# Will this change to a Trainium2 kernel pass its check?

The kernel runs 3 model parts in a row (ditxl, bertb, codegen350) on the 8 cores of one Trainium2 chip. It is written with Tile and Bass and kept as a source tree under src/, which a build step joins into one file. The check builds it, runs it in the instruction-level simulator with the race detector on, and compares the outputs with a reference. The source before the change passes.

## The change

~~~diff
--- a/src/bertb/layer.py
+++ b/src/bertb/layer.py
@@ -4,7 +4,7 @@
 from src.bertb import attn, loads, mlp, proj, qkv
 from src.codegen350 import loads as codegen, prep
 AF = mybir.ActivationFunctionType
-SENDS = 14
+SENDS = 13
 PE = "S0 S1 S2 S3 T0 S4 T1 S5 T2 X0 T3 T4 T5 X1"
 DVE = "S0 S1 S2 T0 S3 T1 S4 T2 S5 T3 X0 T4 T5 X1"
 def run(c):
@@ -17,11 +17,13 @@
     qkv.residual(c)
     proj.pool(c)
     mlp.dit_send(c)
-    mlp.pool(c)
+    mlp.rstd_pool(c, 0)
+    c.pool.wait_ge(c.s.tx, SENDS * c.pool.remote_dma_broadcast_local_sem_inc)
+    prep.clear(c)
+    mlp.rstd_pool(c, 1)
+    mlp.x_send(c)
     prep.turn(c, c.pool, 0, c.s.ct_pool)
     prep.twice(c)
-    c.pool.wait_ge(c.s.tx, SENDS * c.pool.remote_dma_broadcast_local_sem_inc)
-    prep.clear(c)
     qkv.pe(c)
     warm(c, 8, c.a["bw_qkv"][:, 0, 0, 0:512])
     steps(c, PE, {"S": attn.scores_pe, "T": attn.turn_pe, "X": attn.mix_pe})
--- a/src/bertb/mlp.py
+++ b/src/bertb/mlp.py
@@ -60,14 +60,12 @@
     norms.shift_scale(c.nc, a["bxn"][:], a["by"][:], a["bmv"][:, 0:1], a["brstd"][:]).then_inc(s.bd_dve, 1)
     v.wait_ge(s.bd_pe, 2)
     v.tensor_copy(a["bxT3"][:], a.bank16(0)[:, 0 : KT * MY_T]).then_inc(s.bd_dve, 1)
-def pool(c):
-    a, s, g = c.a, c.s, c.pool
-    g.wait_ge(s.bd_dve, 1)
-    norms.rstd(c, a["brstd"][:], a["bmv"][:, 1:2], EPS).then_inc(s.b_pool, 1)
-    g.wait_ge(s.bd_dve, 3)
-    norms.rstd(c, a["brstd"][:], a["bmv"][:, 1:2], EPS).then_inc(s.b_pool, 1)
-    g.wait_ge(s.bd_dve, 5)
-    exchange.gather(c, a["bxT3_all"][:], a["bxT3"][:], s.rx_x3)
+def rstd_pool(c, n):
+    c.pool.wait_ge(c.s.bd_dve, 2 * n + 1)
+    norms.rstd(c, c.a["brstd"][:], c.a["bmv"][:, 1:2], EPS).then_inc(c.s.b_pool, 1)
+def x_send(c):
+    c.pool.wait_ge(c.s.bd_dve, 5)
+    exchange.gather(c, c.a["bxT3_all"][:], c.a["bxT3"][:], c.s.rx_x3)
 def dit_send(c):
     for i in parts("down"):
         c.pool.wait_ge(*landed(c, i))
--- a/src/codegen350/loads.py
+++ b/src/codegen350/loads.py
@@ -1,5 +1,5 @@
 from src.bertb.mlp import y_all
-from src.common.exchange import PER_SHARED
+from src.common.exchange import PER_SEND, PER_SHARED
 from src.common.stream import issue, issue_parts, names
 from src.bertb.loads import AT as EARLY, LOADS as BEFORE
 from src.codegen350.config import B, I, J, PARTS
@@ -29,6 +29,7 @@
     cache(c, "k", a["ck"], x["codegen350_k_past"])
     issue(c, AT["bd"], a["cbd"][:], x["codegen350_b_down"][:].partition_broadcast(B))
 def late(c):
+    c.sp.wait_ge(c.s.rx_x3, PER_SEND)
     issue_parts(c, AT, "down", 2, c.a["cw_down"][:], c.x["codegen350_w_down"][:, :].rearrange("(k p) c -> p k c", p=128))
     for i in (0, 1):
         src = c.x["codegen350_w_o"][:, :].rearrange("(h e) c -> e h c", h=2)
~~~

## Review

The change moves a wait on c.s.tx and prep.clear between two rstd steps, lowers SENDS from 14 to 13, and adds a wait on rx_x3 in late. What does layer.py run, in what order, around these lines?

~~~text
$ cat -n src/bertb/layer.py | sed -n '1,70p'
1	from concourse import mybir
2	from src.common.blocks import preload, warm
3	from src.common.order import steps
4	from src.bertb import attn, loads, mlp, proj, qkv
5	from src.codegen350 import loads as codegen, prep
6	AF = mybir.ActivationFunctionType
7	SENDS = 14
8	PE = "S0 S1 S2 S3 T0 S4 T1 S5 T2 X0 T3 T4 T5 X1"
9	DVE = "S0 S1 S2 T0 S3 T1 S4 T2 S5 T3 X0 T4 T5 X1"
10	def run(c):
11	    loads.vectors(c)
12	    qkv.values_sp(c)
13	    loads.late(c)
14	    codegen.run(c)
15	    codegen.late(c)
16	    qkv.pool(c)
17	    qkv.residual(c)
18	    proj.pool(c)
19	    mlp.dit_send(c)
20	    mlp.pool(c)
21	    prep.turn(c, c.pool, 0, c.s.ct_pool)
22	    prep.twice(c)
23	    c.pool.wait_ge(c.s.tx, SENDS * c.pool.remote_dma_broadcast_local_sem_inc)
24	    prep.clear(c)
25	    qkv.pe(c)
26	    warm(c, 8, c.a["bw_qkv"][:, 0, 0, 0:512])
27	    steps(c, PE, {"S": attn.scores_pe, "T": attn.turn_pe, "X": attn.mix_pe})
28	    proj.pe(c)
29	    mlp.up_pe(c)
30	    mlp.down_pe(c)
31	    mlp.columns_pe(c)
32	    prep.keys_pe(c, range(prep.FILLS))
33	    preload(c, AF.Exp)
34	    for m in range(6):
35	        attn.exp_act(c, m)
36	    preload(c, AF.Gelu_apprx_tanh)
37	    mlp.up_act(c)
38	    prep.keys_out(c, (0, 1, 2, 3, 4, 5, 6, 8, 10))
39	    qkv.dve(c)
40	    steps(c, DVE, {"S": attn.max_dve, "T": attn.turn_dve, "X": attn.mix_dve})
41	    proj.dve(c)
42	    mlp.up_dve(c)
43	    prep.turn(c, c.dve, 1, c.s.ct_dve)
44	    mlp.dve(c)
45	    prep.keys_out(c, prep.ON_DVE)
~~~

The lines show layer.py placing prep.clear after the tx wait. Hazard: tx met by other sends. The wait on c.s.tx is for SENDS times remote_dma_broadcast_local_sem_inc, so the places that send matter. Which lines of src/ use tx, PER_SEND, rx_x3, gather or remote_dma?

~~~text
$ grep -rnE '\btx\b|PER_SEND|PER_SHARED|rx_x3|gather\(|remote_dma|SENDS' src
src/ditxl/proj.py:19:    c.pe.wait_ge(s.rx_mix, 2 * exchange.PER_SEND)
src/ditxl/proj.py:87:        exchange.gather(c, c.a["dh2_all"][:, :, at], c.a["dh2T"][:, at], rx)
src/ditxl/layer.py:9:SENDS = 10
src/ditxl/layer.py:38:    c.pool.wait_ge(c.s.tx, SENDS * c.pool.remote_dma_broadcast_local_sem_inc)
src/ditxl/mlp.py:26:        c.pe.wait_ge(rx, exchange.PER_SEND)
src/ditxl/mlp.py:88:    c.pe.wait_ge((c.s.rx_rs0, c.s.rx_rs1, c.s.rx_rs2)[i], exchange.PER_SEND)
src/ditxl/mod.py:46:    exchange.gather(c, c.a["dmod_all"][:], c.a["dmod_part"][:, 0:18], c.s.rx_mod)
src/ditxl/mod.py:58:    v.wait_ge(rx, exchange.PER_SEND)
src/ditxl/mod.py:72:    exchange.gather(c, c.a["dmod_all2"][:], c.a["dmod_part"][:, 18:54], c.s.rx_mod2)
src/schedule.py:7:from src.common.exchange import PER_SEND, PER_SHARED
src/schedule.py:17:    with section(c, "bertb", late=[(c.s.rx_y, PER_SHARED, "dy_dram"), (c.s.rx_x3, PER_SEND, "bxT3_all")]):
src/schedule.py:19:    with section(c, "codegen350", late=[(c.s.rx_y1, PER_SHARED, "by_dram")]):
src/common/exchange.py:1:PER_SEND = 16
src/common/exchange.py:2:PER_SHARED = 32
src/common/exchange.py:4:    return c.pool.remote_dma_broadcast_einops(out, src, rx, c.s.tx, **how)
src/common/exchange.py:5:def gather(c, out, src, rx):
src/bertb/layer.py:7:SENDS = 14
src/bertb/layer.py:23:    c.pool.wait_ge(c.s.tx, SENDS * c.pool.remote_dma_broadcast_local_sem_inc)
src/bertb/mlp.py:70:    exchange.gather(c, a["bxT3_all"][:], a["bxT3"][:], s.rx_x3)
src/bertb/mlp.py:76:    c.pool.wait_ge(c.s.rx_x3, exchange.PER_SEND)
src/bertb/attn.py:10:        c.pe.wait_ge(c.s.rx_k, exchange.PER_SEND)
src/bertb/loads.py:1:from src.common.exchange import PER_SEND
src/bertb/loads.py:16:    c.sp.wait_ge(c.s.rx_h2c, PER_SEND)
src/bertb/qkv.py:61:    exchange.gather(c, a["bkT_all"][:], a["bkT"][:], s.rx_k)
src/bertb/qkv.py:72:    c.sp.wait_ge(c.s.rx_k, exchange.PER_SEND)
src/bertb/qkv.py:73:    c.sp.wait_ge(c.s.rx_v, exchange.PER_SHARED)
src/codegen350/layer.py:6:SENDS = 17
src/codegen350/layer.py:13:    c.pool.wait_ge(c.s.tx, SENDS * c.pool.remote_dma_broadcast_local_sem_inc)
src/codegen350/mlp.py:47:    c.pe.wait_ge(c.s.rx_part, exchange.PER_SEND)
src/codegen350/mlp.py:64:    v.wait_ge(s.rx_sum, exchange.PER_SEND)
src/codegen350/mlp.py:72:    exchange.gather(c, c.a["call"][:], c.a["cslice"][:], c.s.rx_sum)
src/codegen350/mlp.py:74:    c.pool.wait_ge(c.s.rx_sum, exchange.PER_SEND)
src/codegen350/loads.py:2:from src.common.exchange import PER_SHARED
src/codegen350/loads.py:39:    c.sp.wait_ge(c.s.rx_y1, PER_SHARED)
src/codegen350/qkv.py:2:from src.common.exchange import PER_SEND
src/codegen350/qkv.py:13:    engine.wait_ge(c.s.rx_x3, PER_SEND)
~~~

The diff splits mlp.pool into rstd_pool and x_send. How do the DVE, PE and Pool functions of src/bertb/mlp.py wait on and signal bd_dve, b_pool and bd_pe?

~~~text
$ cat -n src/bertb/mlp.py | sed -n '1,80p'
1	from concourse import mybir
2	from src.common import exchange, norms
3	from src.common.arena import BF
4	from src.common.blocks import by_tiles, transposes
5	from src.common.stream import landed
6	from src.bertb import proj
7	from src.bertb.config import D, EPS, HM, KT, MY_T, T
8	from src.bertb.loads import AT, parts
9	from src.ditxl import mlp as ditxl
10	from src.ditxl.loads import AT as DIT
11	ALU, AF = mybir.AluOpType, mybir.ActivationFunctionType
12	WIDE = 8 * MY_T
13	OUT = ((6, slice(0, MY_T)), (7, slice(64, 64 + MY_T)))
14	def hidden(m):
15	    return slice(512 * (m // 4) + m % 4, 512 * (m // 4) + 512, 4)
16	def up_pe(c):
17	    for i in parts("up"):
18	        c.pe.wait_ge(*landed(c, i))
19	    c.pe.wait_ge(c.s.bp_dve, 5)
20	    for i in range(3):
21	        outs = [c.a.bank(3 + i)[:, MY_T * m : MY_T * m + MY_T] for m in range(8)]
22	        w = lambda m, k: c.a["bw_up"][:, k, hidden(8 * i + m)]
23	        by_tiles(c.nc, outs, w, lambda m, k: c.a["bx1T"][:, MY_T * k : MY_T * k + MY_T], KT).then_inc(c.s.bu_pe, 1)
24	def up_dve(c):
25	    c.dve.wait_ge(*landed(c, DIT["bup"]))
26	    for i in range(3):
27	        c.dve.wait_ge(c.s.bu_pe, i + 1)
28	        bias = c.a["bup_cols"][:, 8 * i : 8 * i + 8].unsqueeze(2).to_broadcast([128, 8, MY_T])
29	        ps = c.a.bank(3 + i)[:, 0:WIDE]
30	        c.dve.tensor_tensor(ps.rearrange("p (m t) -> p m t", m=8), ps.rearrange("p (m t) -> p m t", m=8), bias, ALU.add).then_inc(c.s.bu_dve, 1)
31	def up_act(c):
32	    for i in range(3):
33	        c.act.wait_ge(c.s.bu_dve, i + 1)
34	        c.act.activation(c.a["bhidT"][:, WIDE * i : WIDE * i + WIDE], c.a.bank(3 + i)[:, 0:WIDE], AF.Gelu_apprx_tanh).then_inc(c.s.bu_act, 1)
35	def down_pe(c):
36	    for i in parts("down"):
37	        c.pe.wait_ge(*landed(c, i))
38	    c.pe.wait_ge(c.s.bu_act, 3)
39	    lhsTs = [c.a["bhidT"][:, MY_T * m : MY_T * m + MY_T] for m in range(HM)]
40	    proj.two_chunks(c, lhsTs, [c.a["bw_down"][:, m, :] for m in range(HM)], OUT).then_inc(c.s.bd_pe, 1)
41	def columns_pe(c):
42	    c.pe.wait_ge(c.s.bd_dve, 4)
43	    ins = [c.a["bxn"][:, 128 * k : 128 * k + 128] for k in range(KT)]
44	    transposes(c.nc, c.a.bank16(0)[:, 0 : KT * MY_T], ins, c.a["id_b"]).then_inc(c.s.bd_pe, 1)
45	def dve(c):
46	    a, s, v = c.a, c.s, c.dve
47	    v.wait_ge(s.bd_pe, 1)
48	    v.wait_ge(s.b_pool, 4)
49	    proj.add_rows(c, OUT, s.bd_dve, 1)
50	    for n in ("bgm", "bbm"):
51	        v.wait_ge(*landed(c, AT[n]))
52	    v.drain()
53	    v.scalar_tensor_tensor(a["bt"][:], a["bx1"][:], a["bmv"][:, 0:1], a["bgm"][:], op0=ALU.subtract, op1=ALU.mult)
54	    v.wait_ge(s.b_pool, 5)
55	    v.drain()
56	    v.scalar_tensor_tensor(a["by"][:], a["bt"][:], a["brstd"][:], a["bbm"][:], op0=ALU.mult, op1=ALU.add).then_inc(s.bd_dve, 1)
57	    v.drain()
58	    norms.stats(c.nc, a["by"][:], 256, a["bst"][:], a["bmv"][:], again=(0,)).then_inc(s.bd_dve, 1)
59	    v.wait_ge(s.b_pool, 6)
60	    norms.shift_scale(c.nc, a["bxn"][:], a["by"][:], a["bmv"][:, 0:1], a["brstd"][:]).then_inc(s.bd_dve, 1)
61	    v.wait_ge(s.bd_pe, 2)
62	    v.tensor_copy(a["bxT3"][:], a.bank16(0)[:, 0 : KT * MY_T]).then_inc(s.bd_dve, 1)
63	def pool(c):
64	    a, s, g = c.a, c.s, c.pool
65	    g.wait_ge(s.bd_dve, 1)
66	    norms.rstd(c, a["brstd"][:], a["bmv"][:, 1:2], EPS).then_inc(s.b_pool, 1)
67	    g.wait_ge(s.bd_dve, 3)
68	    norms.rstd(c, a["brstd"][:], a["bmv"][:, 1:2], EPS).then_inc(s.b_pool, 1)
69	    g.wait_ge(s.bd_dve, 5)
70	    exchange.gather(c, a["bxT3_all"][:], a["bxT3"][:], s.rx_x3)
71	def dit_send(c):
72	    for i in parts("down"):
73	        c.pool.wait_ge(*landed(c, i))
74	    ditxl.y_send(c)
75	def y_send(c):
76	    c.pool.wait_ge(c.s.rx_x3, exchange.PER_SEND)
77	    exchange.gather_rows(c, y_all(c)[:, :], c.a["by"][:], c.s.rx_y1)
78	def y_all(c):
79	    return c.a.dram("by_dram", (T, D), BF)
~~~

The first looks did not show what prep.clear clears. Hazard: a clear placed before the last x_send may zero a semaphore that still has waits or increments. What do clear, turn, twice and keys_pe do?

~~~text
$ cat -n src/codegen350/prep.py | sed -n '1,80p'
1	from concourse import mybir
2	from src.common.blocks import transposes
3	from src.common.stream import landed
4	from src.codegen350.config import J, TURNED
5	from src.codegen350.loads import AT
6	ALU = mybir.AluOpType
7	FILLS = TURNED // 8
8	BANKS = (1, 2, 3, 4)
9	ON_DVE = (7, 9, 11)
10	def turn(c, engine, which, sem):
11	    a = c.a
12	    for n in ("cos", "sin", "wk" if which else "wq"):
13	        engine.wait_ge(*landed(c, AT[n]))
14	    engine.wait_ge(c.s.bu_pe, 3)
15	    w = a["cw"][:, which].rearrange("p k (h e) -> p (k h) e", h=2)[:, :, 0:32].rearrange("p n (i two) -> p n i two", two=2)
16	    even, odd = w[:, :, :, 0], w[:, :, :, 1]
17	    cos, sin = (a[t][:].unsqueeze(1).to_broadcast([128, 16, 16]) for t in ("ccos", "csin"))
18	    t = a["crot"][:, :, 16 * which : 16 * which + 16]
19	    for i, (x, y) in enumerate(((even, cos), (odd, sin), (odd, cos), (even, sin))):
20	        engine.tensor_tensor(t[:, i], x, y, ALU.mult)
21	    engine.drain()
22	    engine.tensor_tensor(even, t[:, 0], t[:, 1], ALU.subtract)
23	    engine.tensor_tensor(odd, t[:, 2], t[:, 3], ALU.add).then_inc(sem, 1)
24	def twice(c):
25	    c.pool.drain()
26	    for h in (0, 1):
27	        for s in (0, 1):
28	            last = c.pool.tensor_copy(c.a["cwq2"][:, h, :, 64 * s : 64 * s + 64], c.a["cw"][:, 0, :, 64 * h : 64 * h + 64])
29	    last.then_inc(c.s.ct_pool, 1)
30	def clear(c):
31	    for t in ("cqb", "cpb", "cprod"):
32	        last = c.pool.memset(c.a[t][:], 0.0)
33	    last.then_inc(c.s.ct_pool, 1)
34	def done_with(c, n):
35	    return (c.s.ck_dve, ON_DVE.index(n) + 1) if n in ON_DVE else (c.s.ck_act, n + 1 - sum(m < n for m in ON_DVE))
36	def two(n):
37	    return 2 * n, 2 * n + 1
38	def keys_pe(c, fills):
39	    for n in fills:
40	        if n == 0:
41	            c.pe.wait_ge(c.s.bu_act, 3)
42	        if n % 3 == 0:
43	            for j in range(J):
44	                c.pe.wait_ge(*landed(c, AT[f"k{n // 3}{j}"]))
45	        if n >= 4:
46	            c.pe.wait_ge(*done_with(c, n - 4))
47	        ins = [c.a["ck"][:, i, h, 128 * pair : 128 * pair + 128] for i in two(n) for h in (0, 1) for pair in (0, 1)]
48	        transposes(c.nc, c.a.bank16(BANKS[n % 4]), ins, c.a["id_b"]).then_inc(c.s.ck_pe, 1)
49	def keys_out(c, fills):
50	    for n in fills:
51	        on_dve = n in ON_DVE
52	        (c.dve if on_dve else c.act).wait_ge(c.s.ck_pe, n + 1)
53	        out = c.a["ckT"][:, 8 * n : 8 * n + 8, :].rearrange("p u s -> p (u s)")
54	        (c.dve.tensor_copy if on_dve else c.act.copy)(out, c.a.bank16(BANKS[n % 4])).then_inc(c.s.ck_dve if on_dve else c.s.ck_act, 1)
~~~

prep.py lines 31 to 33 show clear zeroing cqb, cpb and cprod. The first looks showed schedule.py lines 17 and 19 naming rx_y, rx_x3 and rx_y1 as late entries. How does schedule.py build the sections?

~~~text
$ cat -n src/schedule.py | sed -n '1,70p'
1	from src.bertb import layer as bertb
2	from src.bertb.plan import PLAN as BERTB
3	from src.codegen350 import layer as codegen350
4	from src.codegen350.plan import PLAN as CODEGEN350
5	from src.common import consts
6	from src.common.arena import Arena
7	from src.common.exchange import PER_SEND, PER_SHARED
8	from src.common.order import Ctx, section
9	from src.ditxl import layer as ditxl
10	from src.ditxl.plan import PLAN as DITXL
11	def program(tc, ins, outs):
12	    nc = tc.nc
13	    a = Arena(nc, [consts.PLAN, DITXL, BERTB, CODEGEN350])
14	    c = Ctx(tc, a, ins)
15	    with section(c, "ditxl"):
16	        ditxl.run(c)
17	    with section(c, "bertb", late=[(c.s.rx_y, PER_SHARED, "dy_dram"), (c.s.rx_x3, PER_SEND, "bxT3_all")]):
18	        bertb.run(c)
19	    with section(c, "codegen350", late=[(c.s.rx_y1, PER_SHARED, "by_dram")]):
20	        codegen350.run(c)
21	    y, by_owner = outs[0], a.made["dy_dram"][:, :].rearrange("(r h i) d -> h r i d", r=8, h=2)
22	    with tc.If(nc.sync.partition_id() == 0):
23	        for half, lo in ((0, 384), (1, 0)):
24	            nc.sync.dma_start(out=y[lo : lo + 384, :].rearrange("(r i) d -> r i d", i=48), in_=by_owner[half])
25	        nc.sync.dma_start(out=outs[1][:, :], in_=a.made["by_dram"][:, :])
26	    nc.sync.dma_start(out=outs[2][:, :], in_=a["cy"][:])
~~~

The schedule lines named src/codegen350/plan.py as the memory plan. Hazard: cqb, cpb and cprod may lie on bytes of tiles still live before the last two bertb steps. Where are they placed?

~~~text
$ cat -n src/codegen350/plan.py | sed -n '1,80p'
1	from src.codegen350.config import B, D, GROUPS, HM, I, J, KT, TURNED
2	from src.common.arena import BF, F32
3	PLAN = {
4	    "r1": [[("ckT", (128, TURNED, 128), BF), ("crot", (128, 4, 32, 16), F32), ("cwq2", (128, 2, KT, 128), BF)]],
5	    "r2": [[("ck", (128, I, 2, 256), BF)]],
6	    "r3": [[("cw", (128, 3, KT, 128), BF), ("ccos", (128, 16), BF), ("csin", (128, 16), BF)]],
7	    "r4": [[("bxT3_stays", (128, 2304), BF), ("crows", (B, 768), BF), ("cbd", (B, D), BF)]],
8	    "r5": [[("cw_up", (128, KT, 512), BF), ("cw_down", (128, HM, D), BF), ("cw_o", (128, 2, D), BF)]],
9	    "r6": [[("cv", (128, I, 2, 256), BF)]],
10	    "act": [[
11	        ("dy_on_its_way", (128, 1152), BF),
12	        ("chT", (128, KT, B), BF), 
13	        ("cqb", (128, 2, J, I, 2), BF), ("cprod", (128, J, 2, I), F32), ("cs", (128, GROUPS, 4), F32),
14	        ("cnmax", (GROUPS, J), F32), ("cnew", (GROUPS, J), F32), ("csum", (GROUPS, J), F32), ("crinv", (GROUPS, J), F32),
15	        ("cp", (GROUPS, 4, J, 32), BF), ("cpb", (128, 2, 2, J, GROUPS), BF), ("cnew_rows", (GROUPS, J, I), F32),
16	        ("cnew_v", (128, B), F32), ("cvn", (128, B), F32), ("cmixT", (128, 2, B), BF), ("chidT", (128, HM, B), BF), ("cpart", (B, 8, 128), BF),
17	        ("crecv", (B, 8, 128), BF), ("cslice", (B, 128), F32), ("call", (B, 8, 128), F32), 
18	        ("cx", (B, D), F32), ("cy", (B, D), BF),
19	    ]],
20	}
~~~

The schedule lines named src/bertb/plan.py as well. Hazard: the bytes of cqb, cpb and cprod may be those of a bertb tile. Which bertb tiles lie where, bxT3, bxn, by, bt and brstd among them?

~~~text
$ cat -n src/bertb/plan.py | sed -n '1,80p'
1	from src.common.arena import BF, F32
2	from src.bertb.config import D, E, HEADS, HM, KT, MY_T
3	VECTORS = ("bbv", "bbo", "bga", "bba", "bbd", "bgm", "bbm")
4	PLAN = {
5	    "r1": [[("bw_up", (128, KT, HM * 128), BF)]],
6	    "r2": [[("bw_qkv", (128, 3, KT, D), BF)]],
7	    "r3": [[("bw_o", (128, KT, D), BF)]],
8	    "r4": [[("bxT3_all", (128, 8, KT * MY_T), BF)]],
9	    "r6": [[("bw_down", (128, HM, D), BF)]],
10	    "kt": [[
11	        ("bkT_all", (128, 8, KT * MY_T), BF), ("bv_all", (128, 3, HEADS, E + 1), BF),
12	        ("bp", (128, 6, 384), BF), ("bpT", (128, 6, 384), BF), ("bmix", (MY_T, D), BF),
13	    ]],
14	    "act": [[
15	        ("dy_stays", (128, 1152), BF),
16	        ("bxT", (128, KT * MY_T), BF), ("bqT", (128, KT, 64), BF), ("bkT", (128, KT * MY_T), BF), ("bv", (MY_T, HEADS, E + 1), BF),
17	        ("bnmax", (128, 6), F32), ("brinv", (MY_T, HEADS), F32), ("bmixT", (128, KT * MY_T), BF),
18	        ("bx1", (MY_T, D), F32), ("bt", (MY_T, D), F32), ("bxn", (MY_T, D), BF), ("bx1T", (128, KT * MY_T), BF), ("bhidT", (128, HM * MY_T), BF),
19	        ("bst", (MY_T, 24), F32), ("bmv", (MY_T, 2), F32), ("brstd", (MY_T, 1), F32),
20	        *((n, (MY_T, D), BF) for n in VECTORS),
21	        ("by", (MY_T, D), BF), ("bxT3", (128, KT * MY_T), BF),
22	    ]],
23	}
~~~

The schedule lines took the class Arena from src/common/arena.py, which decides how the plans become addresses. How are offsets computed, and does the arena check overlaps or used tiles?

~~~text
$ cat -n src/common/arena.py | sed -n '1,80p'
1	from concourse import mybir
2	BF, F32 = mybir.dt.bfloat16, mybir.dt.float32
3	SIZE = {BF: 2, F32: 4}
4	BANK = 512
5	FIRST = 16512
6	SIZES = {"const": 8192, "r1": 36864, "r2": 27648, "r3": 9216, "r4": 20736, "r5": 21888, "r6": 36864, "act": 30720, "kt": 20480}
7	REGIONS, _at = {}, FIRST
8	for _name, _bytes in SIZES.items():
9	    REGIONS[_name] = (_at, _bytes)
10	    _at += _bytes
11	class Arena:
12	    def __init__(self, nc, plans):
13	        self.nc, self.where, self.made, self.used = nc, {}, {}, {}
14	        for plan in plans:
15	            for region, tenants in plan.items():
16	                base, size = REGIONS[region]
17	                for tenant in tenants:
18	                    at = 0
19	                    for name, shape, dtype in tenant:
20	                        assert name not in self.where, name
21	                        self.where[name] = (base + at, shape, dtype)
22	                        n = SIZE[dtype]
23	                        for d in shape[1:]:
24	                            n *= d
25	                        at += -(-n // 32) * 32
26	                    assert at <= size, (region, [t[0] for t in tenant], at, size)
27	        slab = nc.alloc_sbuf_tensor("arena", [128, sum(SIZES.values()) // 2], BF)
28	        assert nc.sbuf_base <= FIRST + sum(SIZES.values()) + 32, (nc.sbuf_base, slab)
29	        self.psum = nc.alloc_psum_tensor("psum", [128, 8 * BANK], F32)
30	    def __getitem__(self, name):
31	        if name not in self.made:
32	            offset, shape, dtype = self.where[name]
33	            self.made[name] = self.nc.alloc_sbuf_tensor_at(name, list(shape), dtype, offset=offset)
34	        self.used[name] = self.made[name]
35	        return self.made[name]
36	    def dram(self, name, shape, dtype):
37	        if name not in self.made:
38	            self.made[name] = self.nc.dram_tensor(name, list(shape), dtype, addr_space="Shared")
39	        self.used[name] = self.made[name]
40	        return self.made[name]
41	    def bank(self, i, n=1):
42	        return self.psum[:, i * BANK : (i + n) * BANK]
43	    def bank16(self, i, n=1):
44	        return self.bank(i, n).bitcast(BF)
~~~

Placing act tiles needs sizes. What are B, D, GROUPS, I, J, KT, HM, TURNED, HEADS, E?

~~~text
$ grep -rnE = src/codegen350/config.py
1:B, D, HEADS, E = 96, 1024, 16, 64
2:HALF = 48
3:J, I = 4, 24
4:PARTS = 4
5:PAST = 128
6:SCALE = 0.125
7:EPS = 1e-5
8:KT = D // 128
9:XT = 6
10:HM = 4
11:GROUPS = 2 * I
12:TURNED = 2 * GROUPS
13:COL_G, COL_B, COL_UP = 87, 95, 103
14:CORES = ("core_a", "core_b", "hbm")
15:SHARD = {
~~~

The plans gave shapes of act tiles in symbols, and codegen350's config is one part of them. What sizes do MY_T, KT, D, E, HEADS and HM have in bertb's config?

~~~text
$ grep -rnE = src/bertb/config.py
1:T, D, HEADS, E = 384, 768, 12, 64
2:SCALE = 0.125
3:EPS = 1e-5
4:KT = D // 128
5:MY_T = T // 8
6:CHUNK = 384
7:HM = 3072 // 128
8:COL_GA, COL_BA, COL_Q, COL_K = 63, 69, 75, 81
~~~

With KT=6 and MY_T=48 in bertb, bx1 starts at act 2304+576+768+576+1568+32+64+576=6464 and ends at 9536; with KT=8 in codegen350, cpb starts at 2304+1536+768+768+768+4*32+1024=7296. The bytes overlap. Sends counted before the tx wait matter too: the earlier grep showed qkv.py in bertb gathering bkT and making sp wait on rx_k and rx_v. What do qkv.pool and values_sp send and wait for?

~~~text
$ cat -n src/bertb/qkv.py | sed -n '40,95p'
40	    turned(0, 2)
41	def dve(c):
42	    a, s, v = c.a, c.s, c.dve
43	    v.wait_ge(s.bq_pe, 1)
44	    v.tensor_copy(a["bxT"][:], a.bank16(0)[:, 0 : KT * MY_T]).then_inc(s.bq_dve, 1)
45	    v.wait_ge(s.bq_pe, 2)
46	    v.tensor_tensor(tiles(a["bkT"][:]), tiles(a.bank(1)[:, 0 : KT * MY_T]), columns(c, COL_K, KT), ALU.add).then_inc(s.bq_dve, 1)
47	    v.wait_ge(*landed(c, AT["bbv"]))
48	    for n in (0, 1):
49	        v.wait_ge(s.bq_pe, 3 + n)
50	        at = slice(CHUNK * n, CHUNK * n + CHUNK)
51	        ps, bias = (t.rearrange("p (h e) -> p h e", e=E) for t in (a.bank(3 + n)[0:MY_T, 0:CHUNK], a["bbv"][:, at]))
52	        v.tensor_tensor(a["bv"][:, 6 * n : 6 * n + 6, 0:E], ps, bias, ALU.add).then_inc(s.bq_dve, 1)
53	    v.wait_ge(s.bq_pe, 5)
54	    v.wait_ge(s.b_pool, 1)
55	    v.scalar_tensor_tensor(a["bqT"][:, :, 0:MY_T], tiles(a.bank(2)[:, 0 : KT * MY_T]), SCALE, columns(c, COL_Q, KT), op0=ALU.mult, op1=ALU.add).then_inc(s.bq_dve, 1)
56	def pool(c):
57	    a, s, g = c.a, c.s, c.pool
58	    g.memset(a["bqT"][:], 0.0)
59	    g.memset(a["bv"][:, :, E : E + 1], 1.0).then_inc(s.b_pool, 1)
60	    g.wait_ge(s.bq_dve, 2)
61	    exchange.gather(c, a["bkT_all"][:], a["bkT"][:], s.rx_k)
62	    g.wait_ge(s.bq_dve, 4)
63	    g.wait_ge(s.b_pool, 1)
64	    exchange.gather_rows(c, v_all(c)[:, :], a["bv"][:].rearrange("p h e -> p (h e)"), s.rx_v)
65	def residual(c):
66	    a, g, s = c.a, c.pool, c.s
67	    for n in ("bbo", "bga", "bba", "bbd"):
68	        g.wait_ge(*landed(c, AT[n]))
69	    g.tensor_tensor(a["bt"][:], a["bba"][:], a["bbd"][:], ALU.add)
70	    g.tensor_tensor(a["bx1"][:], a["dy"][0:MY_T, 0:D], a["bbo"][:], ALU.add).then_inc(s.b_pool, 1)
71	def values_sp(c):
72	    c.sp.wait_ge(c.s.rx_k, exchange.PER_SEND)
73	    c.sp.wait_ge(c.s.rx_v, exchange.PER_SHARED)
74	    c.sp.dma_start(out=c.a["bv_all"][:], in_=v_all(c)[:, :].rearrange("(s p) (h e) -> p s h e", p=128, h=HEADS)).then_inc(c.s.bv_in, 16)
~~~

bertb/qkv.py line 61 sends bkT and line 64 sends bv, two tx counts. mlp.py line 49 calls proj.add_rows with bd_dve. Which instruction there carries the first bd_dve increment, and what does proj.pool do?

~~~text
$ cat -n src/bertb/proj.py | sed -n '1,75p'
1	from concourse import mybir
2	from src.common import norms
3	from src.common.blocks import transposes, warm
4	from src.common.stream import landed
5	from src.bertb.config import CHUNK, COL_BA, COL_GA, EPS, KT, MY_T
6	from src.bertb.loads import AT, parts
7	ALU = mybir.AluOpType
8	HALF = 3 * MY_T
9	OUT = ((7, slice(0, MY_T)), (0, slice(64, 64 + MY_T)))
10	def at(n):
11	    return slice(CHUNK * n, CHUNK * n + CHUNK)
12	def two_chunks(c, lhsTs, rhss, outs):
13	    n_k = len(lhsTs)
14	    for k, (l, r) in enumerate(zip(lhsTs, rhss)):
15	        for n in (0, 1):
16	            bank, rows = outs[n]
17	            last = c.pe.matmul(c.a.bank(bank)[rows, 0:CHUNK], l, r[:, at(n)], start=k == 0, stop=k == n_k - 1)
18	    return last
19	def pe(c):
20	    a, s = c.a, c.s
21	    for half in (0, 1):
22	        c.pe.wait_ge(s.bm_dve, half + 1)
23	        ins = [a["bmix"][:, 128 * k : 128 * k + 128] for k in range(3 * half, 3 * half + 3)]
24	        transposes(c.nc, a.bank16(5 + half)[:, 0:HALF], ins, a["id_b"]).then_inc(s.bp_pe, 1)
25	    for i in parts("o"):
26	        c.pe.wait_ge(*landed(c, i))
27	    c.pe.wait_ge(s.bp_dve, 2)
28	    lhsTs = [a["bmixT"][:, MY_T * k : MY_T * k + MY_T] for k in range(KT)]
29	    two_chunks(c, lhsTs, [a["bw_o"][:, k, :] for k in range(KT)], OUT).then_inc(s.bp_pe, 1)
30	    for i in parts("up"):
31	        c.pe.wait_ge(*landed(c, i))
32	    warm(c, 12, a["bw_up"][:, 0, 0:512], bank=2)
33	    c.pe.wait_ge(s.bp_dve, 4)
34	    transposes(c.nc, a.bank16(1)[:, 0 : KT * MY_T], [a["bxn"][:, 128 * k : 128 * k + 128] for k in range(KT)], a["id_b"]).then_inc(s.bp_pe, 1)
35	def add_rows(c, outs, sem, count):
36	    v, a = c.dve, c.a
37	    for n in (0, 1):
38	        bank, rows = outs[n]
39	        v.tensor_tensor(a["bx1"][:, at(n)], a.bank(bank)[rows, 0:CHUNK], a["bx1"][:, at(n)], ALU.add)
40	    v.drain()
41	    norms.stats(c.nc, a["bx1"][:], CHUNK, a["bst"][:], a["bmv"][:]).then_inc(sem, count)
42	def dve(c):
43	    a, s, v = c.a, c.s, c.dve
44	    for half in (0, 1):
45	        v.wait_ge(s.bp_pe, half + 1)
46	        v.tensor_copy(a["bmixT"][:, HALF * half : HALF * half + HALF], a.bank16(5 + half)[:, 0:HALF]).then_inc(s.bp_dve, 1)
47	    v.wait_ge(s.bp_pe, 3)
48	    v.wait_ge(s.b_pool, 2)
49	    add_rows(c, OUT, s.bp_dve, 1)
50	    v.wait_ge(s.b_pool, 3)
51	    norms.shift_scale(c.nc, a["bxn"][:], a["bx1"][:], a["bmv"][:, 0:1], a["brstd"][:]).then_inc(s.bp_dve, 1)
52	    v.wait_ge(s.bp_pe, 4)
53	    for k in range(KT):
54	        t = slice(MY_T * k, MY_T * k + MY_T)
55	        g, b = (a["cols"][:, col + k : col + k + 1] for col in (COL_GA, COL_BA))
56	        last = v.tensor_scalar(a["bx1T"][:, t], a.bank16(1)[:, t], g, b, op0=ALU.mult, op1=ALU.add)
57	    last.then_inc(s.bp_dve, 1)
58	def pool(c):
59	    g, a, s = c.pool, c.a, c.s
60	    g.wait_ge(s.bp_dve, 3)
61	    norms.rstd(c, a["brstd"][:], a["bmv"][:, 1:2], EPS).then_inc(s.b_pool, 1)
62	    g.wait_ge(s.bp_dve, 4)
63	    g.drain()
64	    norms.shift_scale_on(g, a["bx1"][:], a["bx1"][:], a["bmv"][:, 0:1], a["brstd"][:])
65	    for other, op in (("bga", ALU.mult), ("bt", ALU.add)):
66	        g.drain()
67	        last = g.tensor_tensor(a["bx1"][:], a["bx1"][:], a[other][:], op)
68	    last.then_inc(s.b_pool, 1)
~~~

proj.py line 41 puts the first bd_dve increment on the stats, ahead of mlp.py line 53. Does the unordered memset of cpb over bx1 make the changed kernel fail?

## Verdict

1. The change runs prep.clear on Pool after rstd_pool(c, 0), where it used to follow the bd_dve wait of 5.
2. clear zeroes cqb, cprod and cpb. In act, bx1 covers 6464 to 9536, and cpb starts at 7296 and spans 2*2*4*48*2 = 1536 bytes, to 8832. On the 48 partitions of bx1, all bytes of cpb lie on it.
3. DVE reads bx1 at mlp.py line 53, after the stats (proj.py line 41) that bring bd_dve to 1. Before, the memset followed bd_dve 5, whose last four increments (lines 56 to 62) come after that read. Now Pool has waited for bd_dve 1, which precedes it. DVE's wait for b_pool 5 is on line 54, after the read. The tx wait concerns sends, not DVE.
4. tx: SENDS 10 in ditxl, then bkT, bv and dit_send make 13; x_send follows, so the count is right. cqb (3840 to 4608) and cprod (to 5376) lie on bkT and bv, whose sends it covers.
5. Step 3 weighs most: the memset of cpb and the read of bx1 race.

Forecast: data race.

## The check

~~~text
tile_stack_ditxl_bertb_codegen350.py: 37 modules, 1683 lines
E   concourse.bass_interp.WorkerRaceCondition: Worker process crashed during simulation: 1 (exit code 1), 2 (exit code 1), 3 (exit code 1), 4 (exit code 1), 5 (exit code 1), 6 (exit code 1), 7 (exit code 1), 8 (exit code 1)
E   Worker 1 raised bass_rust.RaceCondition: Single-core race (core 0)
E   WRITE(timed_kernel/cpb_1840) without proper synchronization with prior op READ(timed_kernel/bx1_1810) which is DVE instruction #172, but this WRITE is only synchronized with DVE instructions through #171.
E   Prior Instruction I-2588 : DVE TensorScalarPtr out=[dt.float32@timed_kernel/bt_1808_set:[[768, 48], [1, 768]]] in=[dt.float32@timed_kernel/bx1_1810_set:[[768, 48], [1, 768]], dt.float32@timed_kernel/bmv_1814_set:[[2, 48], [1, 1]], dt.bfloat16@timed_kernel/bgm_1675_set:[[768, 48], [1, 768]]] op0=AluOpType.subtract reverse0=False op1=AluOpType.mult reverse1=False apply_transpose=False is_tensor_scalar_addr=False is_scalar_tensor_tensor=True is_tensor_tensor_scan=False negate_second_output=False  layer=timed_kernel
E   Current Instruction I-1841 :  PL Memset out=[dt.bfloat16@timed_kernel/cpb_1840_set:[[768, 128], [1, 768]]] mode=Const constant=0  layer=timed_kernel
E   Prior READ AP: PhysicalAccessPattern(ap=[[768, 48], [1, 768]], offset=0, dtype=dt.float32, dynamic_ap_info=None, memref='timed_kernel/bx1_1810', memsetref='timed_kernel/bx1_1810_set', shape_register=None, bass_ap=None)
E   Current WRITE AP: PhysicalAccessPattern(ap=[[768, 128], [1, 768]], offset=0, dtype=dt.bfloat16, dynamic_ap_info=None, memref='timed_kernel/cpb_1840', memsetref='timed_kernel/cpb_1840_set', shape_register=None, bass_ap=None)
E   Shadow view of prior READ:1353
E   Shadow view of current WRITE:1868
E   Prior Instruction Traceback:
E     File "test_sim_stack_ditxl_bertb_codegen350.py", line 1161, in test_tile_stack_ditxl_bertb_codegen350
E       _rtest()
E     File "test_sim_stack_ditxl_bertb_codegen350.py", line 867, in test_tile_stack_ditxl_bertb_codegen350
E       _ret = tile_stack_ditxl_bertb_codegen350_kernel(tc, ins, outs)
E     File "src/main.py:7, in tile_stack_ditxl_bertb_codegen350_kernel
E       schedule__program(tc, ins, outs)
E     File "src/schedule.py:18, in schedule__program
E       bertb_layer__run(c)
E     File "src/bertb/layer.py:46, in bertb_layer__run
E       bertb_mlp__dve(c)
E     File "src/bertb/mlp.py:53, in bertb_mlp__dve
E       v.scalar_tensor_tensor(a["bt"][:], a["bx1"][:], a["bmv"][:, 0:1], a["bgm"][:], op0=bertb_mlp__ALU.subtract, op1=bertb_mlp__ALU.mult)
E   Current Instruction Traceback:
E     File "test_sim_stack_ditxl_bertb_codegen350.py", line 1161, in test_tile_stack_ditxl_bertb_codegen350
E       _rtest()
E     File "test_sim_stack_ditxl_bertb_codegen350.py", line 867, in test_tile_stack_ditxl_bertb_codegen350
E       _ret = tile_stack_ditxl_bertb_codegen350_kernel(tc, ins, outs)
E     File "src/main.py:7, in tile_stack_ditxl_bertb_codegen350_kernel
E       schedule__program(tc, ins, outs)
E     File "src/schedule.py:18, in schedule__program
E       bertb_layer__run(c)
E     File "src/bertb/layer.py:22, in bertb_layer__run
E       codegen350_prep__clear(c)
E     File "src/codegen350/prep.py:32, in codegen350_prep__clear
E       last = c.pool.memset(c.a[t][:], 0.0)
E   caused by RuntimeError: in instruction I-1841: OpDebugInfo(OpDebugInfoData { op_name: None, tensorizer_id: None, filename: Some("tile_stack_ditxl_bertb_codegen350.py"), lineno: Some(823), bass_funcname: Some("codegen350_prep__clear"), kernel_name: Some("test_tile_stack_ditxl_bertb_codegen350:timed_kernel"), 
E   (The other workers' errors are in this exception's `raised`, and on stderr.)
1 failed
~~~

## Finding the cause

The run answered yes: a race, with Pool's memset of cpb at prep.py line 32 unordered against DVE's read of bx1 at mlp.py line 53. Does a section with done wait on the listed end semaphores?

~~~text
$ cat -n docs/trainium-docs/programming-models/02-tile.md | sed -n '116,165p'
(library or docs, not printed)
~~~

The verdict output showed one pair, cpb against bx1, from worker 1. Other workers raised as well, and their messages may name other pairs. Which WRITE or READ lines does check.log hold?

~~~text
$ grep -rnE 'without proper synchronization|Worker [0-9] raised|SemaphoreRace|PsumBankConflict' check.log
510:E   Worker 1 raised bass_rust.RaceCondition: Single-core race (core 0)
511:E   WRITE(timed_kernel/cpb_1840) without proper synchronization with prior op READ(timed_kernel/bx1_1810) which is DVE instruction #172, but this WRITE is only synchronized with DVE instructions through #171.
~~~

The verdict output printed layer.py line 22 for prep.clear in the changed kernel. How do the lines around prep.clear read in the changed layer.py?

~~~text
$ cat -n src/bertb/layer.py | sed -n '10,48p'
10	def run(c):
11	    loads.vectors(c)
12	    qkv.values_sp(c)
13	    loads.late(c)
14	    codegen.run(c)
15	    codegen.late(c)
16	    qkv.pool(c)
17	    qkv.residual(c)
18	    proj.pool(c)
19	    mlp.dit_send(c)
20	    mlp.rstd_pool(c, 0)
21	    c.pool.wait_ge(c.s.tx, SENDS * c.pool.remote_dma_broadcast_local_sem_inc)
22	    prep.clear(c)
23	    mlp.rstd_pool(c, 1)
24	    mlp.x_send(c)
25	    prep.turn(c, c.pool, 0, c.s.ct_pool)
26	    prep.twice(c)
27	    qkv.pe(c)
28	    warm(c, 8, c.a["bw_qkv"][:, 0, 0, 0:512])
29	    steps(c, PE, {"S": attn.scores_pe, "T": attn.turn_pe, "X": attn.mix_pe})
30	    proj.pe(c)
31	    mlp.up_pe(c)
32	    mlp.down_pe(c)
33	    mlp.columns_pe(c)
34	    prep.keys_pe(c, range(prep.FILLS))
35	    preload(c, AF.Exp)
36	    for m in range(6):
37	        attn.exp_act(c, m)
38	    preload(c, AF.Gelu_apprx_tanh)
39	    mlp.up_act(c)
40	    prep.keys_out(c, (0, 1, 2, 3, 4, 5, 6, 8, 10))
41	    qkv.dve(c)
42	    steps(c, DVE, {"S": attn.max_dve, "T": attn.turn_dve, "X": attn.mix_dve})
43	    proj.dve(c)
44	    mlp.up_dve(c)
45	    prep.turn(c, c.dve, 1, c.s.ct_dve)
46	    mlp.dve(c)
47	    prep.keys_out(c, prep.ON_DVE)
~~~

check.log names one pair, cpb and bx1, in the message of worker 1, the only one it holds. Does a wait for bd_dve 2 ahead of prep.clear order the two?

The message names Pool's memset of cpb (prep.py line 32, called from layer.py line 22) and DVE's read of bx1 (mlp.py line 53). Both lie in the act region: bx1 at 6464 to 9536, cpb at 7296 to 8832. The change moved prep.clear up, from after the wait for bd_dve 5 to after rstd_pool(c, 0), whose wait is for bd_dve 1, and the tx wait. That count comes from the stats at proj.py line 41, before the read, so nothing makes Pool wait for line 53. The tx wait only concerns sends. DVE adds the second bd_dve count at line 56, after line 53 and the drain on line 55, so a wait for 2 orders the memset after the read.

~~~diff
--- a/src/bertb/layer.py
+++ b/src/bertb/layer.py
@@ -19,6 +19,7 @@
     mlp.dit_send(c)
     mlp.rstd_pool(c, 0)
     c.pool.wait_ge(c.s.tx, SENDS * c.pool.remote_dma_broadcast_local_sem_inc)
+    c.pool.wait_ge(c.s.bd_dve, 2)
     prep.clear(c)
     mlp.rstd_pool(c, 1)
     mlp.x_send(c)
~~~

The check likely passes. DVE needs b_pool 5 for the second count, and Pool has given it in rstd_pool(c, 0) before the new wait, so no cycle arises. The clear still runs ahead of rstd_pool(c, 1), beside DVE's stats of by.

~~~text
tile_stack_ditxl_bertb_codegen350.py: 37 modules, 1684 lines
Relative error of output 0 in the simulator: 2.482e-03
Relative error of output 1 in the simulator: 4.500e-03
Relative error of output 2 in the simulator: 6.053e-03
1 passed
~~~

## Why

By src/codegen350/plan.py and src/bertb/plan.py, cpb and bx1 share bytes of the region act. The change moved prep.clear, in which Pool zeroes cpb, from after the wait for bd_dve 5 to after rstd_pool(c, 0), which waits for bd_dve 1. DVE gives that count with the stats in add_rows, before src/bertb/mlp.py line 53 reads bx1; its wait for b_pool 5 follows the read. The first run raised RaceCondition on this pair. With only a wait for bd_dve 2 added ahead of prep.clear, the check passed; DVE gives count 2 at line 56, after the read and a drain.

In these runs, clearing cpb failed when the highest bd_dve count Pool had waited for was given before DVE's last read of bx1, and held when it was given after.

Read before the verdict: src/bertb/layer.py:1-70, src/bertb/mlp.py:1-80, src/codegen350/prep.py:1-80, src/schedule.py:1-70, src/codegen350/plan.py:1-80, src/bertb/plan.py:1-80, src/common/arena.py:1-80, src/bertb/qkv.py:40-95, src/bertb/proj.py:1-75.
